# Will this change to a Trainium2 kernel pass its check?

The kernel runs 3 model parts in a row (starcoder3, gmlpb, pe) on the 8 cores of one Trainium2 chip. It is written with Tile and Bass and kept as a source tree under src/, which a build step joins into one file. The check builds it, runs it in the instruction-level simulator with the race detector on, and compares the outputs with a reference. The source before the change passes.

## The change

~~~diff
--- a/src/gmlpb/layer.py
+++ b/src/gmlpb/layer.py
@@ -1,5 +1,6 @@
 from src.common.exchange import meeting
 from src.common.order import section
+from src.common.root import rows_out
 from src.common.setup import turn_vectors
 from src.gmlpb import features, loads, positions, rows
 from src.gmlpb.config import ROWS, TILES
@@ -38,6 +39,8 @@
             meet.scatter_rows(m[f"gm_recv{t}"][:], m[f"gm_part{t}"][:])
         k.rest.fill("gm_parts")
     k.rest.send(2)
+    if b == 0:
+        rows_out(k, "y0_low", m["sc_y0"][:], k.outs[0][:, 0:512], range(5))
     rows.collect(k, b, x, out)
 def run(k):
     m = k.mem
--- a/src/pe/layer.py
+++ b/src/pe/layer.py
@@ -1,6 +1,7 @@
 from src.common.exchange import meeting
 from src.common.order import Ring, section
 from src.common.parts import Parts
+from src.common.root import rows_out
 from src.pe import attend, enter, loads, mlp, owned, qkv
 from src.pe.config import TILES
 def loads_all(k):
@@ -14,7 +15,8 @@
     with meeting(k, [m["pe_h"][:]]) as meet:
         enter.norm(k)
         meet.gather_turned(m["pe_h"][:], m["pe_h_own"])
-    k.rest.send(2)
+    k.rest.send(TILES)
+    rows_out(k, "y1", m["gm_y"][:], k.outs[1][:, :], range(4))
     enter.tables(k)
     k.rest.fill("pe_h")
     qkv.run(k)
@@ -31,6 +33,7 @@
             turns.over(k)
         meet.gather_turned(m["pe_h2"][:], m["pe_h2_own"])
         k.rest.fill("pe_h2")
+    k.rest.output(range(4))
     with meeting(k, recv) as meet:
         with section(k, "pe_mlp"):
             banks, parts = Ring([0, 1, 2, 3]), Parts(k, Ring([4, 5, 6, 7]))
@@ -39,10 +42,11 @@
             banks.over(k)
             parts.banks.over(k)
         send_parts(k, meet)
-        k.rest.fill("pe_out")
+    k.rest.output([4])
     with section(k, "pe_end"):
         sums = Ring([0, 1])
         points = owned.collect(k, 1, m["pe_y"], lambda cols: m["pe_x4"][:, cols], sums)
         sums.over(k)
         k.over(points[-1], "pe_y")
+    rows_out(k, "y2", m["pe_y"][:], k.outs[2][:, :], range(TILES))
 
--- a/src/schedule.py
+++ b/src/schedule.py
@@ -1,5 +1,4 @@
 from src.common import setup
-from src.common.root import rows_out
 from src.common.stream import Stream
 from src.common.vectors import Vectors
 from src.gmlpb import layer as gm_layer
@@ -7,7 +6,6 @@
 from src.pe import layer as pe_layer
 from src.pe import plan as pe_plan
 from src.starcoder3 import layer, plan
-from src.starcoder3.config import A, B
 from src.starcoder3.rest import Rest
 def run(k):
     places = plan.place(k, setup.place(k, plan.S))
@@ -18,23 +16,15 @@
     with k.tc.manual_schedule():
         program(k)
 GAPS = {"upA": 3, "gm_norm": 2, "gm_h": 3, "gm_stats": 2, "gm_mix": 1, "gm_parts": 3}
-GAPS |= {"pe_h": 3, "pe_parts": 3, "pe_h2": 3, "pe_out": 3}
+GAPS |= {"pe_h": 5, "pe_parts": 5, "pe_h2": 0}
 def program(k):
-    y0, y1, y2 = k.outs
     k.rest = Rest(k, GAPS)
     setup.matrices(k)
     layer.first_loads(k)
     layer.queries(k)
     layer.attention(k)
     layer.mlp(k)
-    rows_out(k, "y0_low", k.mem["sc_y0"][:], y0[:, 0:512], range(5))
     gm_layer.run(k)
-    rows_out(k, "y1", k.mem["gm_y"][:], y1[:, :], range(4))
     pe_layer.loads_all(k)
     pe_layer.run(k)
-    rows_out(k, "y2", k.mem["pe_y"][:], y2[:, :], range(3))
-    k.rest.finish()
-    for c in (A, B):
-        rows = y0[128 * c.first : 128 * c.first + c.size, 512:]
-        rows_out(k, f"y0_high{c.name}", k.mem[f"sc_x1{c.name}"][:], rows, c.tiles, 512)
 
--- a/src/starcoder3/rest.py
+++ b/src/starcoder3/rest.py
@@ -1,6 +1,7 @@
 from src.common.exchange import meeting
 from src.common.order import Ring, section
 from src.common.parts import Parts
+from src.common.root import rows_out
 from src.starcoder3 import down
 from src.starcoder3.config import A, B, COLS, TILES
 PIECES = COLS - 1
@@ -26,10 +27,9 @@
                 down.send(k, meet, "high", [t])
         self.sent = complete
     def sums(self, n):
-        k, steps = self.k, range(self.summed, min(self.summed + n, 2 * PIECES))
-        if not steps:
-            return
-        if self.sent < TILES:
+        k, last = self.k, PIECES if self.sent < TILES else 2 * PIECES
+        steps = range(self.summed, min(self.summed + n, last))
+        if not steps or self.sent < A.n:
             return
         with section(k, f"sc_sums{self.summed}"):
             banks = Ring([6, 7])
@@ -37,9 +37,12 @@
                 down.high_rows(k, (A, B)[i // PIECES], 1 + i % PIECES, banks, i % 2)
             banks.over(k)
         self.summed = steps.stop
-    def finish(self):
-        self.gaps = dict(self.gaps, end=PIECES * TILES)
-        self.fill("end")
-        self.send(TILES)
-        self.sums(2 * PIECES)
+    def output(self, tiles):
+        k = self.k
+        for t in tiles:
+            chunk = A if t < B.first else B
+            assert self.summed >= PIECES * (1 if chunk is A else 2)
+            first = 16 * (t - chunk.first)
+            rows = k.mem[f"sc_x1{chunk.name}"][first : first + 16, :]
+            rows_out(k, f"y0_high{t}", rows, k.outs[0][128 * t : 128 * t + 128, 512:], [t], 512)
 
~~~

## Review

The diff moves the y0_high output from program in src/schedule.py, where it followed k.rest.finish(), into a new Rest.output, removes Rest.finish and changes the guards in Rest.sums. This look reads the whole of src/starcoder3/rest.py, named in the diff, to ask how summed, sent and the GAPS counts advance, and what fill does per gap.

~~~text
$ cat -n src/starcoder3/rest.py | sed -n '1,60p'
1	from src.common.exchange import meeting
2	from src.common.order import Ring, section
3	from src.common.parts import Parts
4	from src.starcoder3 import down
5	from src.starcoder3.config import A, B, COLS, TILES
6	PIECES = COLS - 1
7	class Rest:
8	    def __init__(self, k, gaps):
9	        self.k, self.gaps, self.made, self.sent, self.summed, self.turn = k, gaps, 0, 0, 0, 0
10	    def fill(self, gap):
11	        n = self.gaps[gap]
12	        k, groups = self.k, range(self.made, min(self.made + n, PIECES * TILES))
13	        if not groups:
14	            return self.sums(n)
15	        self.turn += 1
16	        with section(k, f"sc_rest{self.turn}"):
17	            parts = Parts(k, Ring([6, 7]), ("act",))
18	            for g in groups:
19	                down.group(k, parts, g // PIECES, 1 + g % PIECES)
20	            parts.banks.over(k)
21	        self.made = groups.stop
22	    def send(self, most=1):
23	        k, complete = self.k, min(self.made // PIECES, self.sent + most)
24	        for t in range(self.sent, complete):
25	            with meeting(k, [k.mem[f"sc_high_recv{t}"][:]], "late") as meet:
26	                down.send(k, meet, "high", [t])
27	        self.sent = complete
28	    def sums(self, n):
29	        k, steps = self.k, range(self.summed, min(self.summed + n, 2 * PIECES))
30	        if not steps:
31	            return
32	        if self.sent < TILES:
33	            return
34	        with section(k, f"sc_sums{self.summed}"):
35	            banks = Ring([6, 7])
36	            for i in steps:
37	                down.high_rows(k, (A, B)[i // PIECES], 1 + i % PIECES, banks, i % 2)
38	            banks.over(k)
39	        self.summed = steps.stop
40	    def finish(self):
41	        self.gaps = dict(self.gaps, end=PIECES * TILES)
42	        self.fill("end")
43	        self.send(TILES)
44	        self.sums(2 * PIECES)
~~~

rest.py lines 10 to 39 showed that fill makes groups until PIECES * TILES exist and afterwards calls sums, and that sums calls down.high_rows. The import on line 4 leads to src/starcoder3/down.py. What do group, send and high_rows read and write, and what does high_rows wait for?

~~~text
$ cat -n src/starcoder3/down.py | sed -n '1,70p'
1	from src.common.collect import add_parts, shifted
2	from src.starcoder3.config import A, B, CHUNKS, COLS, P, ROWS, UP_BLOCKS
3	from src.starcoder3.residual import bias
4	def group(k, parts, t, j, ready=None):
5	    m, chunk = k.mem, A if t < B.first else B
6	    hid, at = m[f"sc_hid{chunk.name}"], P * (t - chunk.first)
7	    pairs = [(hid[:, b, at : at + P], m[f"sc_wdown{b}"][:, 512 * j : 512 * j + 512]) for b in range(UP_BLOCKS)]
8	    if j == 0:
9	        parts.group(f"sc_low_part{t}", m[f"sc_low_part{t}"][:], pairs, ready)
10	    else:
11	        out = m[f"sc_high_part{t}"][:, 512 * (j - 1) : 512 * j]
12	        parts.group(f"sc_high_part{t}", out, pairs, ready)
13	def send(k, meet, which, tiles):
14	    for t in tiles:
15	        meet.scatter_rows(k.mem[f"sc_{which}_recv{t}"][:], k.mem[f"sc_{which}_part{t}"][:])
16	def low_rows(k, bank):
17	    m, cols = k.mem, slice(0, 512)
18	    received = [m[f"sc_low_recv{t}"][:] for t in range(5)]
19	    residual = [(shifted(k, c.rows, 16 * c.first, ROWS), m[f"sc_x1{c.name}"][:, cols]) for c in CHUNKS]
20	    psum, summed = add_parts(k, bank, received, ROWS, [bias(k, 1, 0, ROWS)] + residual)
21	    k.DVE.wait(summed)
22	    return k.DVE.mark(k.dve.tensor_copy(m["sc_y0"][:], psum))
23	def high_rows(k, chunk, j, banks, on_act):
24	    m, rows, cols, bank = k.mem, chunk.rows, slice(512 * j, 512 * j + 512), banks.take(k.PE)
25	    x1 = m[f"sc_x1{chunk.name}"]
26	    received = [m[f"sc_high_recv{t}"][:, 512 * (j - 1) : 512 * j] for t in chunk.tiles]
27	    residual = m["ident"][0:rows, 0:rows], x1[:, cols]
28	    psum, summed = add_parts(k, bank, received, rows, [bias(k, 1, j, rows), residual])
29	    line, copy = (k.ACT, k.act.copy) if on_act else (k.DVE, k.dve.tensor_copy)
30	    line.wait(summed)
31	    point = line.mark(copy(x1[:, cols], psum))
32	    banks.free(point)
33	    return point
34	assert COLS == 6
~~~

down.py lines 23 to 33 showed high_rows reading sc_high_recv of a chunk and overwriting sc_x1 through ACT or DVE; no wait on the arrival stands there. Where are rows_out, the chunks A and B, and TILES defined or used?

~~~text
$ grep -rnE 'rows_out|Chunk|^(TILES|CHUNKS|A|B|A, B|P|ROWS|COLS)\b.*=|sc_x1|sc_high|rest\.(fill|send|output|finish)' src
src/starcoder3/down.py:11:        out = m[f"sc_high_part{t}"][:, 512 * (j - 1) : 512 * j]
src/starcoder3/down.py:12:        parts.group(f"sc_high_part{t}", out, pairs, ready)
src/starcoder3/down.py:19:    residual = [(shifted(k, c.rows, 16 * c.first, ROWS), m[f"sc_x1{c.name}"][:, cols]) for c in CHUNKS]
src/starcoder3/down.py:25:    x1 = m[f"sc_x1{chunk.name}"]
src/starcoder3/down.py:26:    received = [m[f"sc_high_recv{t}"][:, 512 * (j - 1) : 512 * j] for t in chunk.tiles]
src/starcoder3/config.py:1:P = 128
src/starcoder3/config.py:6:TILES, WINDOW_TILES = 5, 4
src/starcoder3/config.py:9:COLS = WIDTH // 512
src/starcoder3/config.py:10:ROWS = 16 * TILES
src/starcoder3/config.py:11:class Chunk:
src/starcoder3/config.py:18:A, B = Chunk("A", 0, 2), Chunk("B", 2, 3)
src/starcoder3/config.py:19:CHUNKS = (A, B)
src/starcoder3/layer.py:95:        k.rest.fill("upA")
src/starcoder3/layer.py:103:    k.rest.send()
src/starcoder3/plan.py:10:        at(f"sc_x1{c.name}", [c.rows, WIDTH], BF16, s + 6144 * i, ("start", "end"))
src/starcoder3/plan.py:29:        at(f"sc_high_part{t}", [128, 512 * (COLS - 1)], BF16, RB + SLOT * t + 1024, (("sc_upB", "sc_upB", "gm_1", "gm_1", "gm_1")[t], "pe_in"))
src/starcoder3/plan.py:30:        at(f"sc_high_recv{t}", [128, 512 * (COLS - 1)], BF16, RD + 5120 * t, ("gm_0", "end"))
src/starcoder3/rest.py:25:            with meeting(k, [k.mem[f"sc_high_recv{t}"][:]], "late") as meet:
src/starcoder3/loads.py:48:        name, rows_ = f"sc_x1{c.name}", x[16 * c.first : 16 * c.first + c.rows, :]
src/starcoder3/residual.py:10:    x1 = m[f"sc_x1{chunk.name}"]
src/starcoder3/residual.py:18:    stats, x1 = k.mem["small"][:, 6 * j : 6 * j + 6], k.mem[f"sc_x1{chunk.name}"]
src/starcoder3/residual.py:23:    x1, n, mv = m[f"sc_x1{chunk.name}"], m[f"sc_n2{chunk.name}"], small[:, 50:52]
src/pe/config.py:1:P = 128
src/pe/config.py:4:ROWS = 16 * TILES
src/pe/config.py:8:COLS = WIDTH // 512
src/pe/layer.py:17:    k.rest.send(2)
src/pe/layer.py:19:    k.rest.fill("pe_h")
src/pe/layer.py:25:        k.rest.fill("pe_parts")
src/pe/layer.py:33:        k.rest.fill("pe_h2")
src/pe/layer.py:42:        k.rest.fill("pe_out")
src/schedule.py:2:from src.common.root import rows_out
src/schedule.py:30:    rows_out(k, "y0_low", k.mem["sc_y0"][:], y0[:, 0:512], range(5))
src/schedule.py:32:    rows_out(k, "y1", k.mem["gm_y"][:], y1[:, :], range(4))
src/schedule.py:35:    rows_out(k, "y2", k.mem["pe_y"][:], y2[:, :], range(3))
src/schedule.py:36:    k.rest.finish()
src/schedule.py:39:        rows_out(k, f"y0_high{c.name}", k.mem[f"sc_x1{c.name}"][:], rows, c.tiles, 512)
src/common/rows.py:2:P, OWN = 128, 16
src/common/root.py:3:def rows_out(k, name, rows, out, tiles, first=0, stream="late"):
src/gmlpb/config.py:1:P = 128
src/gmlpb/config.py:3:ROWS, TILES = 64, 4
(46 lines in all)
~~~

The grep placed rows_out at src/common/root.py line 3, A at tiles 0 and 1, B from tile 2 with 3 tiles, and sc_high_part until pe_in. Some of the diff's hunks lie in src/pe/layer.py. How often does fill run there per gap, and is 25 made and every tile sent when output runs?

~~~text
$ cat -n src/pe/layer.py | sed -n '1,60p'
1	from src.common.exchange import meeting
2	from src.common.order import Ring, section
3	from src.common.parts import Parts
4	from src.pe import attend, enter, loads, mlp, owned, qkv
5	from src.pe.config import TILES
6	def loads_all(k):
7	    k.stream.send([loads.tables(k), loads.w_qkv(k), loads.weights(k, "o"), loads.biases(k), loads.scales(k)])
8	    k.stream.send([loads.weights(k, "up"), loads.weights(k, "down")])
9	def send_parts(k, meet):
10	    for t in range(TILES):
11	        meet.scatter_rows(k.mem[f"pe_recv{t}"][:], k.mem[f"pe_part{t}"][:])
12	def run(k):
13	    m = k.mem
14	    with meeting(k, [m["pe_h"][:]]) as meet:
15	        enter.norm(k)
16	        meet.gather_turned(m["pe_h"][:], m["pe_h_own"])
17	    k.rest.send(2)
18	    enter.tables(k)
19	    k.rest.fill("pe_h")
20	    qkv.run(k)
21	    attend.run(k)
22	    recv = [m[f"pe_recv{t}"][:] for t in range(TILES)]
23	    with meeting(k, recv + [m["pe_h2"][:]]) as meet:
24	        send_parts(k, meet)
25	        k.rest.fill("pe_parts")
26	        with section(k, "pe_mid"):
27	            sums, turns = Ring([0, 1]), Ring([2, 3])
28	            ready = owned.collect(k, 0, m["pe_x4"], lambda cols: m["gm_y"][0:48, :], sums)
29	            owned.norm(k, ready, turns)
30	            sums.over(k)
31	            turns.over(k)
32	        meet.gather_turned(m["pe_h2"][:], m["pe_h2_own"])
33	        k.rest.fill("pe_h2")
34	    with meeting(k, recv) as meet:
35	        with section(k, "pe_mlp"):
36	            banks, parts = Ring([0, 1, 2, 3]), Parts(k, Ring([4, 5, 6, 7]))
37	            ready = mlp.up(k, banks)
38	            mlp.down(k, parts, ready[-1])
39	            banks.over(k)
40	            parts.banks.over(k)
41	        send_parts(k, meet)
42	        k.rest.fill("pe_out")
43	    with section(k, "pe_end"):
44	        sums = Ring([0, 1])
45	        points = owned.collect(k, 1, m["pe_y"], lambda cols: m["pe_x4"][:, cols], sums)
46	        sums.over(k)
47	        k.over(points[-1], "pe_y")
~~~

The grep named src/common/root.py line 3 as the home of rows_out with stream "late" by default. This look reads that file to ask which engine or queue carries the gather and the output.

~~~text
$ cat -n src/common/root.py | sed -n '1,60p'
1	from src.common.exchange import meeting
2	from src.common.kern import BF16
3	def rows_out(k, name, rows, out, tiles, first=0, stream="late"):
4	    n, width = len(tiles), rows.shape[-1]
5	    all_ = k.nc.dram_tensor(name, [n, 8, 16, width], BF16)
6	    with meeting(k, [all_[:]], stream) as meet:
7	        meet.gather(all_[:], rows.rearrange_multi_partition("(t p) f -> t p f", t=n), "R t p f -> S t R p f")
8	    k.sp.dma_start(out=out, in_=all_[:].rearrange("t r p f -> (t r p) f")[:, first:])
~~~

pe/layer.py lines 12 to 42 showed fill running once per gap; whether 25 groups are made was not shown. root.py line 6 opens a late meeting, line 8 issues the DMA on sp. Hazards: assertion on summed, sc_high_recv arrival, lifetimes of sc_y0 and gm_y, queue order. From the diff, how do fills and sends add up in gmlpb/layer.py?

~~~text
$ cat -n src/gmlpb/layer.py | sed -n '1,65p'
1	from src.common.exchange import meeting
2	from src.common.order import section
3	from src.common.setup import turn_vectors
4	from src.gmlpb import features, loads, positions, rows
5	from src.gmlpb.config import ROWS, TILES
6	from src.pe.config import SCALE
7	def vectors(k):
8	    with section(k, "gm_vectors"):
9	        turn_vectors(k, 1, 5, scaled=[("pe_b_q", SCALE)])
10	def weights(k):
11	    for b in range(2):
12	        k.stream.send(loads.w_in(k, b) + loads.w_out(k, b) + [loads.positions(k, b)])
13	    k.stream.send(loads.late_biases(k))
14	def prepare(k, b):
15	    positions.permute(k, b)
16	    positions.transpose(k, b)
17	    positions.constants(k, b)
18	def block(k, b, x, out):
19	    m = k.mem
20	    outs = [m["gm_h"][:], m["gm_allstats"][:]] + [m[f"gm_recv{t}"][:] for t in range(TILES)]
21	    with meeting(k, outs) as meet:
22	        k.rest.fill("gm_norm")
23	        rows.norm(k, b, x)
24	        meet.gather(m["gm_h"][:], m["gm_h_own"][:], "R q b t -> S q b R t")
25	        k.rest.fill("gm_h")
26	        features.gates(k, b)
27	        stats = m["gm_stats"][:].rearrange("p t s -> p (t s)")
28	        meet.gather(m["gm_allstats"][:].rearrange("p c t s -> p c (t s)"), stats, "R p f -> S p R f")
29	        features.values(k, b)
30	        if b == 0:
31	            prepare(k, 1)
32	        k.rest.fill("gm_stats")
33	        features.normalize(k, b)
34	        k.rest.fill("gm_mix")
35	        features.mix(k, b)
36	        features.output(k, b)
37	        for t in range(TILES):
38	            meet.scatter_rows(m[f"gm_recv{t}"][:], m[f"gm_part{t}"][:])
39	        k.rest.fill("gm_parts")
40	    k.rest.send(2)
41	    rows.collect(k, b, x, out)
42	def run(k):
43	    m = k.mem
44	    block(k, 0, lambda: m["sc_y0"][0:ROWS, :], "gm_x")
45	    block(k, 1, lambda: m["gm_x"][:], "gm_y")
~~~

The import on root.py line 1 and on pe/layer.py line 1 leads to src/common/exchange.py. This look asks what a meeting waits for after its transfers.

~~~text
$ cat -n src/common/exchange.py | sed -n '1,70p'
1	from contextlib import contextmanager
2	from src.common.kern import EVERYONE
3	class Meeting:
4	    def __init__(self, cc):
5	        self.cc, self.turn = cc, 0
6	    def exchange(self, out, mine, whole=None, **pattern):
7	        sem = self.cc.sems[self.turn]
8	        self.turn += 1
9	        n = self.cc.remote_dma_broadcast_einops(out, mine, remote_sem=sem, **pattern)
10	        self.cc.wait_inc(sem, n, acquire=[out if whole is None else whole])
11	    def gather(self, out, mine, pattern):
12	        self.exchange(out, mine, repeat=pattern)
13	    def scatter(self, out, mine, pattern):
14	        self.exchange(out, mine, rearrange=pattern)
15	    def gather_turned(self, all_, own):
16	        self.gather(all_.rearrange("q c b t -> q c (b t)"), own[:].rearrange("q b t -> q (b t)"), "R q f -> S q R f")
17	    def scatter_rows(self, received, parts):
18	        self.scatter(received, parts, "R (S p) f -> S (R p) f")
19	@contextmanager
20	def meeting(k, outs, stream=None, n=None):
21	    with k.tc.collective(replica_groups=EVERYONE, shared_outs=outs, sems=n or len(outs), stream=stream) as cc:
22	        one = Meeting(cc)
23	        yield one
24	        assert one.turn == (n or len(outs)), "a semaphore of the meeting is not used"
~~~

gmlpb/layer.py lines 44 and 45 run the block twice, so gaps there give 22 groups; exchange.py line 10 acquires each arrival. That leaves upA, the lifetimes and the queue order. Besides sc_x1A and sc_x1B, the sources in the diff for rows_out are sc_y0, gm_y and pe_y. Where are they placed, overwritten and released, and who calls over or upA?

~~~text
$ grep -rnE 'sc_y0|gm_y|pe_y|gm_x"|def (at|over|section|place|take|free)\b|k\.over\(|release|upA|PHASES|phases|stream=' src
src/stages.py:1:STAGES = """start sc_ln1 sc_kv sc_q sc_att sc_collectA sc_upA sc_upB gm_0 gm_1
src/starcoder3/down.py:22:    return k.DVE.mark(k.dve.tensor_copy(m["sc_y0"][:], psum))
src/starcoder3/layer.py:63:    with section(k, "sc_upA0"):
src/starcoder3/layer.py:73:    with section(k, "sc_upA1"):
src/starcoder3/layer.py:95:        k.rest.fill("upA")
src/starcoder3/layer.py:105:        k.over(down.low_rows(k, 7), 7, "sc_y0")
src/starcoder3/kv.py:22:        k.over(done, "sc_v_dup", PSUM)
src/starcoder3/kv.py:26:        k.over(done, "sc_k_dup", TURNED)
src/starcoder3/q.py:39:                k.over(point, bank)
src/starcoder3/plan.py:5:def place(k, s):
src/starcoder3/plan.py:16:    at("sc_h2A_own", [128, KT, A.rows], BF16, places["h2own"], ("sc_collectA", "sc_upA"))
src/starcoder3/plan.py:17:    at("sc_h2B_own", [128, KT, 48], BF16, places["h2own"] + 1536, ("sc_collectA", "sc_upA"))
src/starcoder3/plan.py:18:    at("sc_hidA", [128, UP_BLOCKS, 256], BF16, places["att"], ("sc_upA", "gm_1"))
src/starcoder3/plan.py:19:    at("sc_hidB", [128, UP_BLOCKS, 384], BF16, places["att"] + 3072, ("sc_upA", "gm_1"))
src/starcoder3/plan.py:21:    at("sc_n2B", [48, WIDTH], BF16, RB + SLOT, ("sc_collectA", "sc_upA"))
src/starcoder3/plan.py:22:    at("sc_h2A", [128, 8, KT, A.rows], BF16, RA, ("sc_collectA", "sc_upA"))
src/starcoder3/plan.py:28:        at(f"sc_low_recv{t}", [128, 512], BF16, RC + SLOT * t, ("sc_upA", "gm_0"))
src/starcoder3/plan.py:31:    at("sc_affine", [128, 4, KT], F32, places["end"] + 2560, ("start", "sc_upA"))
src/starcoder3/plan.py:32:    at("vec_rows1", [128, 128], BF16, places["end"] + 2944, ("start", "sc_upA"))
src/starcoder3/plan.py:34:    at("sc_y0", [ROWS, 512], BF16, places["end"], ("gm_0", "end"))
src/starcoder3/plan.py:44:        base, first = (RE, "sc_att") if b < 3 else (RF, "sc_upA")
src/starcoder3/ln1.py:19:            k.over(point, f"sc_h_own{g}")
src/starcoder3/ln1.py:38:            k.over(point, name, 4 + i)
src/starcoder3/residual.py:37:    k.over(list(last.values()), f"sc_h2{chunk.name}_own")
src/pe/owned.py:29:    k.over(list(last.values()), "pe_h2_own")
src/pe/layer.py:28:            ready = owned.collect(k, 0, m["pe_x4"], lambda cols: m["gm_y"][0:48, :], sums)
src/pe/layer.py:45:        points = owned.collect(k, 1, m["pe_y"], lambda cols: m["pe_x4"][:, cols], sums)
src/pe/layer.py:47:        k.over(points[-1], "pe_y")
src/pe/plan.py:4:def place(k, places):
src/pe/plan.py:38:    at("pe_y", [ROWS, WIDTH], BF16, RD + 31744, ("pe_mlp", "end"))
src/pe/enter.py:8:        small, y = m["small"], m["gm_y"][0:ROWS, :]
src/pe/enter.py:18:        k.over(point, 0, "pe_h_own")
src/pe/enter.py:32:            k.over(done, 6 + i, name)
src/pe/qkv.py:23:            k.over(point, which)
src/pe/qkv.py:30:                k.over(copied, 2)
src/pe/qkv.py:37:        k.over(k.ACT.mark(k.act.copy(m["pe_v"][:], view)), 5, "pe_v")
src/schedule.py:20:GAPS = {"upA": 3, "gm_norm": 2, "gm_h": 3, "gm_stats": 2, "gm_mix": 1, "gm_parts": 3}
src/schedule.py:30:    rows_out(k, "y0_low", k.mem["sc_y0"][:], y0[:, 0:512], range(5))
src/schedule.py:32:    rows_out(k, "y1", k.mem["gm_y"][:], y1[:, :], range(4))
src/schedule.py:35:    rows_out(k, "y2", k.mem["pe_y"][:], y2[:, :], range(3))
(83 lines in all)
~~~

The diff relies on section and Ring from src/common/order.py for the sums and for the edge between engines and freed memory. This look reads that file, named in the imports of the diff's files, to ask what section and Ring.over make each engine wait for.

~~~text
$ cat -n src/common/order.py | sed -n '1,60p'
1	from contextlib import contextmanager
2	class Line:
3	    def __init__(self, k, engine, name):
4	        self.k, self.engine, self.count = k, engine, 0
5	        self.sem = k.tc.alloc_semaphore(name)
6	    def mark(self, instruction):
7	        instruction.then_inc(self.sem, 1)
8	        self.count += 1
9	        return self, self.count, self.k.section_id
10	    def wait(self, *points):
11	        for point in points:
12	            if isinstance(point, list):
13	                self.wait(*point)
14	            elif point and point[2] == self.k.section_id:
15	                self.engine.wait_ge(point[0].sem, point[1])
16	    def wait_own(self):
17	        self.engine.wait_ge(self.sem, self.count)
18	class Ring:
19	    def __init__(self, buffers):
20	        self.buffers, self.credit, self.turn, self.at = list(buffers), [None] * len(buffers), 0, 0
21	    def take(self, writer):
22	        self.at = self.turn % len(self.buffers)
23	        self.turn += 1
24	        writer.wait(self.credit[self.at])
25	        return self.buffers[self.at]
26	    def free(self, points, at=None):
27	        self.credit[self.at if at is None else at] = points
28	    def over(self, k):
29	        for name, points in zip(self.buffers, self.credit):
30	            if points:
31	                k.over(points, name)
32	@contextmanager
33	def section(k, name):
34	    k.section_id += 1
35	    for line in k.lines:
36	        line.count = 0
37	    k.touched, k.listed, done = {}, {}, {}
38	    with k.tc.tile_critical(name=name, done=done):
39	        yield
40	        for name, tensor in k.touched.items():
41	            points = k.listed.get(name) or [(line, line.count) for line in k.lines if line.count]
42	            for point in points:
43	                done.setdefault((point[0].sem, point[1]), []).append(tensor[:])
44	        for line in k.lines:
45	            if line.count:
46	                done.setdefault((line.sem, line.count), [])
47	    k.touched = k.listed = None
~~~

order.py lines 38 to 46 give every touched tensor either listed points or all marked counts, so the sums release sc_x1 after both ACT and DVE; sc_y0 stays until end in plan.py line 34. The upA count stays open. The greps pointed to layer.py lines 95, 103 and 105: how often does fill run there?

~~~text
$ cat -n src/starcoder3/layer.py | sed -n '56,110p'
56	            parts.banks.over(k)
57	        meet.gather_turned(m["sc_h2A"][:], m["sc_h2A_own"])
58	        attend.send(k, meet, [TILES - 1])
59	        gm_layer.vectors(k)
60	        hidden_a(k)
61	        meet.gather_turned(m["sc_h2B"][:], m["sc_h2B_own"])
62	def hidden_a(k):
63	    with section(k, "sc_upA0"):
64	        banks, sums = Ring([4, 5, 6, 7]), Ring([0, 1])
65	        for b in range(2):
66	            up.block(k, A, b, banks)
67	        for j in range(COLS):
68	            residual.piece_stats(k, B, j, residual.collect_piece(k, B, j, sums))
69	        for b in range(2, 4):
70	            up.block(k, A, b, banks)
71	        banks.over(k)
72	        sums.over(k)
73	    with section(k, "sc_upA1"):
74	        turns, banks = Ring([2, 3]), Ring([4, 5, 6, 7])
75	        n, scaled = residual.norm(k, B)
76	        residual.turn(k, B, n, scaled, turns, (1,))
77	        for b in range(4, UP_BLOCKS):
78	            up.block(k, A, b, banks)
79	        turns.over(k)
80	        banks.over(k)
81	    k.stream.hold(["sc_h2A"])
82	    k.stream.send([loads.w_down(k, b) for b in range(3, UP_BLOCKS)])
83	    gm_layer.weights(k)
84	def low_columns(k, tiles, meet):
85	    with section(k, f"sc_low{tiles[0]}"):
86	        parts = Parts(k, Ring([4, 5, 6]))
87	        for t in tiles:
88	            down.group(k, parts, t, 0)
89	        parts.banks.over(k)
90	    down.send(k, meet, "low", tiles)
91	def mlp(k):
92	    m = k.mem
93	    with meeting(k, [m[f"sc_low_recv{t}"][:] for t in range(TILES)]) as meet:
94	        low_columns(k, A.tiles, meet)
95	        k.rest.fill("upA")
96	        with section(k, "sc_upB"):
97	            banks = Ring(range(4))
98	            for b in range(UP_BLOCKS):
99	                up.block(k, B, b, banks)
100	            banks.over(k)
101	        low_columns(k, B.tiles, meet)
102	        gm_layer.prepare(k, 0)
103	    k.rest.send()
104	    with section(k, "sc_low"):
105	        k.over(down.low_rows(k, 7), 7, "sc_y0")
~~~

layer.py line 95 runs upA once, so 3 + 2 * 11 gives 25 groups, sends reach 2, 4 and then 5, and the sums come to 5 and 10 before output. Still open from root.py line 7: the late y1 read of gm_y. Which placements in the plans share its bytes, and until which stage?

~~~text
$ grep -rnE 'at\(f?"pe_(x4|y|h|part|recv|h_own|w|h2)|gm_(x|y)["\]]|"gm_\{?|^STAGES|^gm_|^pe_| pe_in|^R[A-F]\b.*=|SLOT.*= ' src
src/stages.py:1:STAGES = """start sc_ln1 sc_kv sc_q sc_att sc_collectA sc_upA sc_upB gm_0 gm_1
src/stages.py:2:pe_in pe_att pe_mid pe_mlp end""".split()
src/starcoder3/plan.py:3:SLOT = 6144
src/starcoder3/plan.py:4:RA, RB, RC, RD, RE, RF, S = 0, 31232, 61952, 92672, 129536, 147968, 166400
src/starcoder3/plan.py:18:    at("sc_hidA", [128, UP_BLOCKS, 256], BF16, places["att"], ("sc_upA", "gm_1"))
src/starcoder3/plan.py:19:    at("sc_hidB", [128, UP_BLOCKS, 384], BF16, places["att"] + 3072, ("sc_upA", "gm_1"))
src/starcoder3/plan.py:27:        at(f"sc_low_part{t}", [128, 512], BF16, RB + SLOT * t, ("sc_upB", "gm_0"))
src/starcoder3/plan.py:28:        at(f"sc_low_recv{t}", [128, 512], BF16, RC + SLOT * t, ("sc_upA", "gm_0"))
src/starcoder3/plan.py:29:        at(f"sc_high_part{t}", [128, 512 * (COLS - 1)], BF16, RB + SLOT * t + 1024, (("sc_upB", "sc_upB", "gm_1", "gm_1", "gm_1")[t], "pe_in"))
src/starcoder3/plan.py:30:        at(f"sc_high_recv{t}", [128, 512 * (COLS - 1)], BF16, RD + 5120 * t, ("gm_0", "end"))
src/starcoder3/plan.py:34:    at("sc_y0", [ROWS, 512], BF16, places["end"], ("gm_0", "end"))
src/starcoder3/plan.py:45:        at(f"sc_wdown{b}", [128, WIDTH], BF16, base + SLOT * (b % 3), (first, "gm_1"))
src/pe/layer.py:28:            ready = owned.collect(k, 0, m["pe_x4"], lambda cols: m["gm_y"][0:48, :], sums)
src/pe/plan.py:6:    at("pe_wqkv", [128, KT, 384], BF16, RE, ("pe_in", "pe_in"))
src/pe/plan.py:7:    at("pe_wo", [128, 1, WIDTH], BF16, RE + 6144, ("pe_in", "pe_att"))
src/pe/plan.py:8:    at("pe_wup", [128, KT, 512], BF16, RE + 8192, ("pe_in", "pe_mlp"))
src/pe/plan.py:9:    at("pe_wdown", [128, UP_BLOCKS, WIDTH], BF16, RF, ("pe_in", "pe_mlp"))
src/pe/plan.py:17:    at("pe_h_own", [128, KT, ROWS], BF16, places["h2own"] + 1024, ("pe_in", "pe_in"))
src/pe/plan.py:18:    at("pe_h2_own", [128, KT, ROWS], BF16, places["h2own"] + 1792, ("pe_mid", "pe_mid"))
src/pe/plan.py:19:    at("pe_h", [128, 8, KT, ROWS], BF16, RA, ("pe_in", "pe_in"))
src/pe/plan.py:20:    at("pe_h2", [128, 8, KT, ROWS], BF16, RA + 6144, ("pe_mid", "pe_mlp"))
src/pe/plan.py:32:        at(f"pe_part{t}", [128, WIDTH], BF16, RA + 12800 + 2048 * t, ("pe_att", "pe_mlp"))
src/pe/plan.py:33:        at(f"pe_recv{t}", [128, WIDTH], BF16, RA + 18944 + 2048 * t, ("pe_att", "pe_mlp"))
src/pe/plan.py:34:    at("pe_x4", [ROWS, WIDTH], F32, RA + 25088, ("pe_mid", "pe_mlp"))
src/pe/plan.py:37:    at("pe_hid", [128, UP_BLOCKS, TOKENS], BF16, places["mix"] + 768, ("pe_mlp", "pe_mlp"))
src/pe/plan.py:38:    at("pe_y", [ROWS, WIDTH], BF16, RD + 31744, ("pe_mlp", "end"))
src/pe/enter.py:8:        small, y = m["small"], m["gm_y"][0:ROWS, :]
src/schedule.py:20:GAPS = {"upA": 3, "gm_norm": 2, "gm_h": 3, "gm_stats": 2, "gm_mix": 1, "gm_parts": 3}
src/schedule.py:32:    rows_out(k, "y1", k.mem["gm_y"][:], y1[:, :], range(4))
src/gmlpb/layer.py:8:    with section(k, "gm_vectors"):
src/gmlpb/layer.py:20:    outs = [m["gm_h"][:], m["gm_allstats"][:]] + [m[f"gm_recv{t}"][:] for t in range(TILES)]
src/gmlpb/layer.py:22:        k.rest.fill("gm_norm")
src/gmlpb/layer.py:24:        meet.gather(m["gm_h"][:], m["gm_h_own"][:], "R q b t -> S q b R t")
src/gmlpb/layer.py:25:        k.rest.fill("gm_h")
src/gmlpb/layer.py:27:        stats = m["gm_stats"][:].rearrange("p t s -> p (t s)")
src/gmlpb/layer.py:28:        meet.gather(m["gm_allstats"][:].rearrange("p c t s -> p c (t s)"), stats, "R p f -> S p R f")
src/gmlpb/layer.py:32:        k.rest.fill("gm_stats")
src/gmlpb/layer.py:34:        k.rest.fill("gm_mix")
src/gmlpb/layer.py:38:            meet.scatter_rows(m[f"gm_recv{t}"][:], m[f"gm_part{t}"][:])
src/gmlpb/layer.py:39:        k.rest.fill("gm_parts")
(123 lines in all)
~~~

These lines did not show where gm_y lies (123 matches, 40 printed), so its lifetime beside late readers stays open; the pe tiles shown lie in RA, RD and above. Open too: rest.py now hands root.py line 7 a sixteen-row slice with t=1, and more late meetings. How does lib treat rearrange_multi_partition and a collective's stream?

~~~text
$ grep -rnE 'rearrange_multi_partition|def collective|stream *(:|=|is|not|in) |streams|def (remote_dma_broadcast_einops|wait_inc)' lib/concourse
(library or docs, not printed)
~~~

The grep did not show how a sixteen-row rearrange is lowered or how late meetings are limited. With those points and the place of gm_y open, does the check agree with the ordering worked out from the lines read?

## Verdict

1. The change moves y0_low and y1 later, makes the high sums earlier, and splits y0_high into one output per tile; finish goes.
2. Counts: upA runs once (layer.py 95) and the block twice (gmlpb/layer.py 44-45), so 3 + 2 * 11 = 25 groups. Sends reach 0, 2, 4, then 5 at pe/layer.py 17. fill then calls sums: pe_h makes 5 (A), pe_parts reaches 10 (B), pe_h2 adds 0. The assertion in output holds.
3. Arrival: exchange.py 10 acquires each sc_high_recv, issued before the sums that read it; its place lasts until end (plan.py 30). Closed.
4. sc_x1 written by ACT and DVE: down.py 31 marks each copy, and order.py 41-43 releases the unlisted tensor after all marked counts. The five gathers read after both, and src shows no later write among the matches printed. Closed on those lines.
5. sc_y0 lives until end (plan.py 34), so the later y0_low keeps its bytes. Closed.
6. Queue order: each moved output follows its producers in program order and lies outside an open default meeting; a cycle is unlikely. Stream limits in lib stay open.
7. Also open: the place of gm_y under the later y1 gather, the field A.n, and the rearrange with t=1.
8. The weightiest risk is the late stream; it likely comes out clean, so the kernel likely passes.

Forecast: passes.

## The check

~~~text
tile_stack_starcoder3_gmlpb_pe.py: 51 modules, 1685 lines
Relative error of output 0 in the simulator: 4.863e-03
Relative error of output 1 in the simulator: 7.430e-03
Relative error of output 2 in the simulator: 7.908e-03
1 passed
~~~

## What the pass rests on

The check passed with the largest relative error 7.908e-03, so no hazard fired. The change's safety rests most on every sum of a chunk standing before the output of its rows. How do the lines of output and sums in the changed src/starcoder3/rest.py enforce that order?

~~~text
$ cat -n src/starcoder3/rest.py | sed -n '28,50p'
28	        self.sent = complete
29	    def sums(self, n):
30	        k, last = self.k, PIECES if self.sent < TILES else 2 * PIECES
31	        steps = range(self.summed, min(self.summed + n, last))
32	        if not steps or self.sent < A.n:
33	            return
34	        with section(k, f"sc_sums{self.summed}"):
35	            banks = Ring([6, 7])
36	            for i in steps:
37	                down.high_rows(k, (A, B)[i // PIECES], 1 + i % PIECES, banks, i % 2)
38	            banks.over(k)
39	        self.summed = steps.stop
40	    def output(self, tiles):
41	        k = self.k
42	        for t in tiles:
43	            chunk = A if t < B.first else B
44	            assert self.summed >= PIECES * (1 if chunk is A else 2)
45	            first = 16 * (t - chunk.first)
46	            rows = k.mem[f"sc_x1{chunk.name}"][first : first + 16, :]
47	            rows_out(k, f"y0_high{t}", rows, k.outs[0][128 * t : 128 * t + 128, 512:], [t], 512)
~~~

Lines 42 to 47 of src/starcoder3/rest.py show that output has one Python assertion on summed at line 44, which emits no instruction; which of the two comes first is set by their places in src/pe/layer.py, where fill("pe_parts") stands before output(range(4)). With that call placed after it and the assertion dropped, does the check report stale rows of output 0?

The order guarded is that the five sums of chunk B, made by fill("pe_parts"), stand before output(range(4)). With the sums placed after that output, tiles 2 and 3 are gathered from sc_x1B before high_rows adds the down projection and bias, while tile 4 is still gathered after. The reads stay ordered before the later writes by Tile, likely, so no race opens; the 512-and-up columns of rows 256 to 511 of output 0 should be stale and the comparison should report wrong values.

~~~diff
--- a/src/pe/layer.py
+++ b/src/pe/layer.py
@@ -24,7 +24,6 @@
     recv = [m[f"pe_recv{t}"][:] for t in range(TILES)]
     with meeting(k, recv + [m["pe_h2"][:]]) as meet:
         send_parts(k, meet)
-        k.rest.fill("pe_parts")
         with section(k, "pe_mid"):
             sums, turns = Ring([0, 1]), Ring([2, 3])
             ready = owned.collect(k, 0, m["pe_x4"], lambda cols: m["gm_y"][0:48, :], sums)
@@ -34,6 +33,7 @@
         meet.gather_turned(m["pe_h2"][:], m["pe_h2_own"])
         k.rest.fill("pe_h2")
     k.rest.output(range(4))
+    k.rest.fill("pe_parts")
     with meeting(k, recv) as meet:
         with section(k, "pe_mlp"):
             banks, parts = Ring([0, 1, 2, 3]), Parts(k, Ring([4, 5, 6, 7]))
--- a/src/starcoder3/rest.py
+++ b/src/starcoder3/rest.py
@@ -41,7 +41,6 @@
         k = self.k
         for t in tiles:
             chunk = A if t < B.first else B
-            assert self.summed >= PIECES * (1 if chunk is A else 2)
             first = 16 * (t - chunk.first)
             rows = k.mem[f"sc_x1{chunk.name}"][first : first + 16, :]
             rows_out(k, f"y0_high{t}", rows, k.outs[0][128 * t : 128 * t + 128, 512:], [t], 512)
~~~

The build and the run likely finish without a race or a deadlock, and output 0 should exceed its tolerance with wrong values because tiles 2 and 3 lack the high sums, while outputs 1 and 2 should stay as they were.

~~~text
tile_stack_starcoder3_gmlpb_pe.py: 51 modules, 1684 lines
Relative error of output 0 in the simulator: 2.838e-01
Relative error of output 1 in the simulator: 7.430e-03
Relative error of output 2 in the simulator: 7.908e-03
E   AssertionError: relative error 2.837997e-01 > 2e-2 in output 0
E   assert 0.2837997396993783 < 0.02
1 failed
~~~

## Why

In the passing version, fill("pe_h") makes the five sums of chunk A and fill("pe_parts") the five of chunk B, both before output(range(4)) in src/pe/layer.py. high_rows in src/starcoder3/down.py copies these sums into sc_x1A and sc_x1B, whose rows output in src/starcoder3/rest.py then gathers tile by tile. With fill("pe_parts") placed after output(range(4)) and the assertion on summed dropped, the relative error of output 0 rose from 4.863e-03 to 2.838e-01, while outputs 1 and 2 kept theirs. The runs do not show which rows were stale, nor isolate the arrival of sc_high_recv, the late stream or the place of gm_y. In these runs, output 0 held where each chunk's high sums stood before the gathers of its rows, and failed where chunk B's sums came after the gathers of tiles 2 and 3.

Read before the verdict: src/starcoder3/rest.py:1-60, src/starcoder3/down.py:1-70, src/pe/layer.py:1-60, src/common/root.py:1-60, src/gmlpb/layer.py:1-65, src/common/exchange.py:1-70, src/common/order.py:1-60, src/starcoder3/layer.py:56-110.
